# Will this change to a Trainium2 kernel pass its check?

The kernel runs 3 model parts in a row (falcon, hunyuan, whisper) on the 8 cores of one Trainium2 chip. It is written with Tile and Bass and kept as a source tree under src/, which a build step joins into one file. The check builds it, runs it in the instruction-level simulator with the race detector on, and compares the outputs with a reference. The source before the change passes.

## The change

~~~diff
--- a/src/common/memory_map.py
+++ b/src/common/memory_map.py
@@ -1,7 +1,7 @@
 from src.common.types import KB
 SBUF_BYTES = 207 * KB + 512
 PHASES = (
-    "f_ln", "f_att0", "f_att1", "f_up0", "f_down0", "f_up1", "f_down1", "f_end",
+    "f_ln", "f_att0", "f_att1", "f_up0", "f_down0", "f_up1", "f_down1", "f_tail", "f_end",
     "h_qkv", "h_att", "h_out", "h_cq", "h_co", "h_norm", "h_up", "h_down",
     "w_self", "w_cross", "w_mlp",
 )
@@ -22,22 +22,24 @@
     "x2_0": (116.5, 4, "f_att1", "f_down0"), "x2_1": (120.5, 4, "f_att1", "f_end"),
     "xn2": (124.5, 2, "f_att1", "f_up0"), "send2": (126.5, 4, "f_att0", "f_up0"),
     "b_down": (130.5, 2, "f_att1", "f_up0"), "b_o": (196.5, 2, "f_att0", "f_up0"),
-    "w_up0": (132.5, 16, "f_att0", "f_up1"), "w_up1": (0, 16, "f_up0", "f_up1"), "w_down": (16, 32, "f_up0", "f_down1"),
+    "w_up0": (132.5, 16, "f_att0", "f_up1"), "w_up1": (0, 16, "f_up0", "f_up1"), "w_down": (16, 32, "f_up0", "f_tail"),
     "h2_0": (172.5, 16, "f_att1", "f_up0"), "h2_1": (52.5, 16, "f_up0", "f_up1"),
-    "hid_0": (188.5, 8, "f_up0", "f_down0"), "hid_1": (68.5, 8, "f_up1", "f_down1"),
+    "hid_0": (188.5, 8, "f_up0", "f_down0"), "hid_1": (68.5, 8, "f_up1", "f_tail"),
     "stage": (76.5, 16, "f_down0", "f_end"), "parts": (94.5, 16, "f_down0", "f_end"),
-    "rows": (148.5, 16, "f_down0", "f_end"), "sum4": (168.5, 8, "f_down0", "f_end"),
+    "rows": (148.5, 16, "f_down0", "f_end"), "sum4": (168.5, 8, "f_down0", "f_tail"),
 }
 HUNYUAN = {
     "x_lo": (176.5, 11, "f_down0", "h_qkv"), "x_hi": (52.5, 5.5, "f_down1", "h_qkv"), "x_own": (124.5, 2.75, "f_down0", "h_out"),
     "w_q": (48, 3.78125, "f_down1", "h_qkv"), "w_k": (11, 3.78125, "f_down1", "h_qkv"), "w_v": (188.5, 3.78125, "f_down1", "h_qkv"),
     "w_mod01": (127.25, 11, "f_down1", "f_down1"), "w_mod2": (140.75, 5.5, "f_down1", "h_qkv"),
-    "b_qkv": (58, 1.03125, "f_down1", "h_qkv"), "keep": (194, 4.5, "f_down1", "h_down"), "heads": (110.5, 8.09375, "f_down1", "h_att"),
+    "b_qkv": (118.625, 1.03125, "f_down1", "h_qkv"), "keep": (194, 4.5, "f_down1", "h_down"), "heads": (110.5, 8.09375, "f_down1", "h_att"),
     "xh": (0, 11, "f_down1", "h_qkv"), "hT": (16, 16.5, "f_end", "h_qkv"),
-    "zn": (36, 2.75, "f_end", "h_out"), "z": (43.5, 4.125, "f_end", "h_out"), "text": (127.25, 13.5, "h_qkv", "h_out"),
+    "zn": (36, 2.75, "f_end", "h_out"), "z": (43.5, 4.125, "f_end", "h_out"), "text": (127.25, 13.5, "f_tail", "h_out"),
     "pt": (176.5, 13.5, "h_att", "h_att"), "mix": (190, 2.0625, "h_att", "h_att"),
     "Kall": (94.25, 8, "h_qkv", "h_co"), "Vall": (102.25, 5.5625, "h_qkv", "h_co"), "mixg": (78.5, 5.5, "h_qkv", "h_out"),
-    "w_o": (146.25, 30.25, "h_qkv", "h_out"), "w_cq": (0, 30.25, "h_att", "h_cq"), "w_co": (48, 30.25, "h_att", "h_co"),
+    "w_o0": (59, 5.5, "f_tail", "h_out"), "w_o12": (64.5, 11, "f_end", "h_out"), "w_o34": (164.5, 11, "f_end", "h_out"),
+    "w_o5": (38.75, 2.75, "f_end", "h_out"), "w_cq": (0, 30.25, "h_att", "h_cq"),
+    "w_co01": (48, 11, "h_att", "h_co"), "w_co2345": (59, 19.25, "h_cq", "h_co"),
     "keep2": (198.5, 5.125, "h_qkv", "h_down"),
     "mixT": (30.5, 2.0625, "h_out", "h_out"), "u": (33, 3, "h_out", "h_out"),
     "xpT": (113.3125, 4.125, "h_out", "h_up"), "x1T": (117.4375, 4.125, "h_out", "h_co"), "x1b": (121.5625, 2.0625, "h_out", "h_cq"),
--- a/src/common/weights.py
+++ b/src/common/weights.py
@@ -5,11 +5,15 @@
 def by_partition(ap):
     return ap.rearrange("(p t) n -> p t n", p=P)
 class Weight:
-    def __init__(self, L, name, n, cols, per=None, region=None, at=0):
-        self.per = per = per or n
-        self.chunks = [
-            (k, L.sb(name, [P, min(per, n - k), cols], BF16, region or name, at + 2 * cols * k)) for k in range(0, n, per)
-        ]
+    def __init__(self, L, name, n, cols, per=None, region=None):
+        self.L, self.name, self.n, self.cols, self.per, self.chunks = L, name, n, cols, per or n, []
+        for place in region if isinstance(region, list) else [(region or name, None)]:
+            self.place(*place)
+    def place(self, region, count=None):
+        first = self.per * len(self.chunks)
+        for k in [*range(first, self.n, self.per)][:count]:
+            shape = [P, min(self.per, self.n - k), self.cols]
+            self.chunks.append((k, self.L.sb(self.name, shape, BF16, region, 2 * self.cols * (k - first))))
     def __getitem__(self, key):
         rows, k, cols = key
         if isinstance(k, slice):
@@ -18,8 +22,8 @@
         return self.chunks[k // self.per][1][rows, k % self.per, cols]
     def tiles(self):
         return [tile for _, tile in self.chunks]
-    def loads(self, src, **how):
-        return [Load(tile, [(tile[:], src[:, k:k + tile.shape[1], :])], **how) for k, tile in self.chunks]
+    def loads(self, src, first=0, **how):
+        return [Load(tile, [(tile[:], src[:, k:k + tile.shape[1], :])], **how) for k, tile in self.chunks[first:]]
 def row_of(ap):
     return ap.rearrange("(o n) -> o n", o=1)
 def rows_of(ap, width=P):
--- a/src/falcon/mlp.py
+++ b/src/falcon/mlp.py
@@ -116,10 +116,10 @@
     if last:
         guest, enter = L.fill.emit, L.arena.enter
         run_steps(
-            (compute, 0), (guest,), (compute, 1), (guest,), (finish, 0), (pass_on, 0), (compute, 2), (guest,), (finish, 1),
-            (pass_on, 1), (compute, 3), (guest,), (compute, 4), (enter, "f_end"),
+            (compute, 0), (guest,), (compute, 1), (guest,), (enter, "f_tail"), (finish, 0), (pass_on, 0), (compute, 2), (guest,),
+            (finish, 1), (pass_on, 1), (compute, 3), (guest,), (compute, 4), (enter, "f_end"),
             (guest,), (finish, 2, True), (pass_on, 2), (guest,), (finish, 3, True), (pass_on, 3), (finish, 4, True), (pass_on, 4),
-            (collect, 1), (collect, 2), (collect, 4),
+            (guest,), (collect, 1), (collect, 2), (collect, 4),
         )
         L.fill.drain()
     else:
--- a/src/hunyuan/layer.py
+++ b/src/hunyuan/layer.py
@@ -3,7 +3,6 @@
 from src.common.elementwise import add, repeated
 from src.common.exchange import gather, send
 from src.common.ordering import run_steps
-from src.common.stream import Gate
 from src.common.types import ACT, ALU, BF16, F32
 from src.common.vectors import Columns
 from src.hunyuan.attn import alloc_attention, early_max, self_attention
@@ -15,7 +14,7 @@
     alloc_ffn, down_finish, down_matmul, gate_rows, own_gate, prepare_up, residual_rows, split_gate, up_first, up_second,
 )
 from src.hunyuan.output import centre, co_part, o_group, residual_base, spread, turn_mix
-from src.hunyuan.plan import first_section, load_down, load_mod345_up, load_o, second_section, text_section
+from src.hunyuan.plan import first_section, late_section, load_co, load_down, load_mod345_up, load_o, second_section, text_section
 from src.hunyuan.qkv import alloc_heads, alloc_qkv_phase, ln_apply, ln_moments, ln_roots, qk_turn, qkv_matmul, qkv_norm, turn_tiles
 from src.hunyuan.vectors import mod_finish, mod_matvec, silu_cond, turn_head_vectors, turn_vectors
 COLS = [slice(128 * j, 128 * j + 128) for j in range(33)]
@@ -30,7 +29,7 @@
     first_section(L, behind=x.tile(0)[:, 0:1])
     alloc_qkv_phase(L)
     alloc_heads(L)
-    for unit in (begin_mod01, mod01, first_rows, finish_mod01, first_tiles, more_tiles):
+    for unit in (begin_mod01, mod01, first_rows, finish_mod01, first_tiles, more_tiles, last_rows):
         host.fill.add(unit, L)
 def begin_mod01(L):
     silu_cond(L)
@@ -41,6 +40,7 @@
     ln_roots(L, 0)
     turn_head_vectors(L)
 def first_rows(L):
+    text_section(L, behind=L.m01[:])
     for tt in range(4):
         ln_apply(L, tt)
 def finish_mod01(L):
@@ -53,6 +53,8 @@
 def more_tiles(L):
     turn_tiles(L, 2, 3)
     qkv_matmul(L, 0)
+def last_rows(L):
+    load_o(L, behind=L.x.tile(5)[:, 1023:1024])
 def mod2(L):
     mod_matvec(L, "mod2", L.wm2, COLS[0:KT], L.part2[:])
     gather(L, L.m2[:], L.part2[:])
@@ -67,24 +69,22 @@
     L.Vall = L.sb("Vall", [128, 8, 2, 2, E + 1], BF16, "Vall")
     L.mixg = Ring(L, "mixg", [HALF, 8, SL], BF16, 2).all()
     L.exchange.open([L.m2, L.Kall, L.Vall, *L.mixg], 5)
-    text_section(L)
-    load_o(L)
+    late_section(L)
     alloc_attention(L)
     L.kc = L.keep("kc", [128, 2, M_TXT], BF16)
     L.vc = L.keep("vc", [128, 2, 2, E + 1], BF16)
     nc.gpsimd.memset(L.vc[:, :, :, E:E + 1], 1.0)
     nc.gpsimd.memset(L.kc[64:128, :, :], 0.0)
     run_steps(
-        (qkv_norm, L, 0), (qkv_matmul, L, 1), (qkv_norm, L, 1), (qk_turn, L, 0), (qkv_matmul, L, 2), (qkv_norm, L, 2), (qk_turn, L, 1),
-        (ln_moments, L, 1, 0, 3), (qkv_matmul, L, 3), (qkv_norm, L, 3), (qk_turn, L, 2), (ln_moments, L, 1, 3), (ln_roots, L, 1),
-        (qk_turn, L, 3), (ln_apply, L, 4), (ln_apply, L, 5), (turn_tiles, L, 4, 5), (mod2, L), (early_max, L, 0), (qkv_matmul, L, 4),
-        (qkv_norm, L, 4), (qkv_matmul, L, 5), (qkv_norm, L, 5), (qk_turn, L, 4), (early_max, L, 1), (qk_turn, L, 5),
+        (qkv_norm, L, 0), (qkv_matmul, L, 1), (ln_moments, L, 1, 0, 3), (qkv_matmul, L, 2), (qkv_norm, L, 1), (qk_turn, L, 0),
+        (ln_moments, L, 1, 3), (ln_roots, L, 1), (qkv_matmul, L, 3), (qkv_norm, L, 2), (ln_apply, L, 4), (ln_apply, L, 5),
+        (qk_turn, L, 1), (turn_tiles, L, 4, 5), (mod2, L), (qkv_norm, L, 3), (qkv_matmul, L, 4), (qk_turn, L, 2), (qk_turn, L, 3),
+        (qkv_matmul, L, 5), (qkv_norm, L, 4), (early_max, L, 0), (qkv_norm, L, 5), (qk_turn, L, 4), (early_max, L, 1), (qk_turn, L, 5),
     )
     self_attention(L, lambda: keep_warm(L, 3, "pv"), lambda: text_turn(L))
 def output(L):
     nc = L.nc
-    gate = Gate(L.tc, "cross_values")
-    second_section(L, gate)
+    second_section(L)
     nc.scalar.preload_act_table_set("natural_log_exp_and_others")
     L.xpT = L.sb("xpT", [128, KT, OWN], F32, "xpT")
     L.x1T = L.sb("x1T", [128, KT, OWN], F32, "x1T")
@@ -101,7 +101,6 @@
     turn_mix(L, 1)
     text_gain(L)
     text_share(L)
-    gate.open(nc.gpsimd, L.Vall[:])
     for g in range(0, KT, 4):
         o_group(L, g)
 def cross(L):
@@ -116,9 +115,11 @@
     L.exchange.open([L.m345, *L.cAll, L.rall, L.x2tok], 6)
     L.x2T = L.xpT
     alloc_cross(L)
+    load_co(L, behind=L.Vall[:])
+    load_mod345_up(L)
     run_steps(
         (cq_group, L, 0), (add_b_co, L), (cq_group, L, 1), (cq_norm, L, 0), (cq_group, L, 2), (cq_norm, L, 1), (cross_scores, L, 0),
-        (cq_group, L, 3), (cq_norm, L, 2), (cross_scores, L, 1), (cross_turn, L, 0), (load_mod345_up, L, L.Vall[:]), (cross_scores, L, 2),
+        (cq_group, L, 3), (cq_norm, L, 2), (cross_scores, L, 1), (cross_turn, L, 0), (cross_scores, L, 2),
         (cross_values, L, 0), (cq_norm, L, 3), (cross_turn, L, 1), (cross_scores, L, 3), (cross_values, L, 1), (cross_turn, L, 2),
         (keep_warm, L, 2, "mix2"), (turn_mix2, L, 0, 5), (cross_values, L, 2), (cross_turn, L, 3), (co_part, L, 0, 5),
         (cross_values, L, 3), (turn_mix2, L, 5, 8), (mod345, L), (co_part, L, 5, 8), (turn_mix2, L, 8, KT), (keep_warm, L, 1, "var"),
--- a/src/hunyuan/plan.py
+++ b/src/hunyuan/plan.py
@@ -28,9 +28,8 @@
         Load(L.memx, [(L.memx[:], by_tile(L.ins["mem"]))]),
         Load(L.wckv, [(L.wckv[:, i, :, :], by_partition(L.ins[n])) for i, n in enumerate(("w_ck", "w_cv"))]),
     ]
-def square(L, name, rows=by_tile):
-    w = Weight(L, name, KT, D, per=2)
-    return w, w.loads(rows(L.ins[name]))
+def square(L, name, region=None):
+    return Weight(L, name, KT, D, per=2, region=region)
 def late_vectors(L):
     ins = L.ins
     L.late_rows = Rows(L.cols, L.keep("late_rows", [83, 128], BF16), tuple(COLUMNS))
@@ -55,19 +54,26 @@
     L.stream.section("hunyuan_first", [
         cond_row(L), m01, [w_q, w_v], [*mod01_bias(L), *head_vectors(L)], m2, [w_k, *qkv_bias(L)],
     ], behind=behind)
-def text_section(L):
-    L.stream.section("hunyuan_text", [text(L), late_vectors(L)])
-def load_o(L):
-    L.wo, loads = square(L, "w_o", by_partition)
-    L.stream.plain("hunyuan_o", loads)
-def second_section(L, gate):
-    L.wcq, cq = square(L, "w_cq")
-    L.wco, co = square(L, "w_co")
-    L.stream.section("hunyuan_second", [cq, co[:4], gate, co[4:]])
-def load_mod345_up(L, behind):
+def text_section(L, behind):
+    L.wo = square(L, "w_o", [("w_o0", 1)])
+    L.stream.section("hunyuan_text", [text(L), L.wo.loads(by_partition(L.ins["w_o"]))], behind=behind)
+def load_o(L, behind):
+    L.wo.place("w_o12", 2)
+    L.wo.place("w_o34", 2)
+    L.wo.place("w_o5")
+    L.stream.plain("hunyuan_o", L.wo.loads(by_partition(L.ins["w_o"]), 1), behind)
+def late_section(L):
+    L.stream.section("hunyuan_late", [late_vectors(L)])
+def second_section(L):
+    L.wcq, L.wco = square(L, "w_cq"), square(L, "w_co", [("w_co01", 2)])
+    L.stream.section("hunyuan_second", [L.wcq.loads(by_tile(L.ins["w_cq"])), L.wco.loads(by_tile(L.ins["w_co"]))])
+def load_co(L, behind):
+    L.wco.place("w_co2345")
+    L.stream.plain("hunyuan_co", L.wco.loads(by_tile(L.ins["w_co"]), 2), behind)
+def load_mod345_up(L):
     L.wm345, m345 = w_mod(L, 3 * D, 3 * D, "w_mod345")
     L.wup = Weight(L, "w_up", KT, HID, per=3)
-    L.stream.plain("w_mod345", [*m345, *L.wup.loads(by_tile(L.ins["w_up"]))], behind)
+    L.stream.plain("w_mod345", [*m345, *L.wup.loads(by_tile(L.ins["w_up"]))])
 def load_down(L, behind):
     L.wdn = Weight(L, "w_down", HT, D, per=2)
     L.stream.plain("hunyuan_down", L.wdn.loads(by_tile(L.ins["w_down"])), behind)
~~~

## Review

The change moves weight regions, adds phase f_tail, and replaces a gate by behind-loads. Which of the source files holds the arena?

~~~text
$ wc -l src/*
     1 src/NAME
   206 src/build.py
    54 src/common/arena.py
    26 src/common/constants.py
    14 src/common/elementwise.py
    88 src/common/exchange.py
    45 src/common/handover.py
    17 src/common/matmul.py
    95 src/common/memory_map.py
    18 src/common/mlp.py
    41 src/common/norms.py
    28 src/common/ordering.py
    12 src/common/ownership.py
    29 src/common/pipeline.py
    46 src/common/program.py
    19 src/common/show_map.py
    13 src/common/softmax.py
    61 src/common/stream.py
    15 src/common/types.py
    31 src/common/vectors.py
    26 src/common/weights.py
   101 src/falcon/attention.py
    23 src/falcon/config.py
    93 src/falcon/layer.py
    59 src/falcon/ln1.py
   135 src/falcon/mlp.py
    88 src/falcon/oproj.py
    66 src/falcon/plan.py
    84 src/falcon/qkv.py
    47 src/falcon/tables.py
    60 src/falcon/traffic.py
    74 src/falcon/weave.py
    80 src/hunyuan/attn.py
    21 src/hunyuan/config.py
   116 src/hunyuan/cross.py
   162 src/hunyuan/layer.py
   108 src/hunyuan/mlp.py
    57 src/hunyuan/output.py
    73 src/hunyuan/plan.py
    83 src/hunyuan/qkv.py
    47 src/hunyuan/vectors.py
    12 src/main.py
    41 src/schedule.py
    34 src/whisper/config.py
    71 src/whisper/constants.py
   120 src/whisper/cross_attn.py
    83 src/whisper/cross_kv.py
    72 src/whisper/layer.py
    59 src/whisper/layernorm.py
    41 src/whisper/mlp.py
    60 src/whisper/plan.py
    83 src/whisper/self_attn.py
  3138 total
~~~

The change edits region offsets and phases in src/common/memory_map.py. Which regions exist, and with which offsets, sizes and phase spans?

~~~text
$ cat -n src/common/memory_map.py | sed -n '1,80p'
1	from src.common.types import KB
2	SBUF_BYTES = 207 * KB + 512
3	PHASES = (
4	    "f_ln", "f_att0", "f_att1", "f_up0", "f_down0", "f_up1", "f_down1", "f_end",
5	    "h_qkv", "h_att", "h_out", "h_cq", "h_co", "h_norm", "h_up", "h_down",
6	    "w_self", "w_cross", "w_mlp",
7	)
8	class Region:
9	    def __init__(self, lo, size, first, last):
10	        self.lo, self.size, self.used = int(lo), int(size), 0
11	        self.first, self.last = PHASES.index(first), PHASES.index(last)
12	def regions_of(layer, table):
13	    return {f"{layer}.{name}": Region(lo * KB, size * KB, first, last) for name, (lo, size, first, last) in table.items()}
14	FALCON = {
15	    "w_q": (0, 8, "f_ln", "f_att1"), "w_k": (8, 8, "f_ln", "f_att1"), "w_v": (16, 8, "f_ln", "f_att1"),
16	    "qk": (24, 8, "f_ln", "f_att1"), "v": (32, 4.5, "f_ln", "f_att1"), "alibi": (36.5, 16, "f_ln", "f_att1"),
17	    "w_o": (52.5, 64, "f_ln", "f_att1"),
18	    "early": (116.5, 32, "f_ln", "f_ln"),
19	    "neg": (148.5, 12, "f_ln", "f_att1"), "weights": (160.5, 6, "f_ln", "f_att1"), "wT": (166.5, 6, "f_ln", "f_att1"),
20	    "hag01": (172.5, 16, "f_ln", "f_att0"), "hag2": (188.5, 8, "f_ln", "f_att1"),
21	    "ln": (196.5, 2, "f_ln", "f_ln"), "keep": (198.5, 7.5, "f_ln", "f_end"),
22	    "x2_0": (116.5, 4, "f_att1", "f_down0"), "x2_1": (120.5, 4, "f_att1", "f_end"),
23	    "xn2": (124.5, 2, "f_att1", "f_up0"), "send2": (126.5, 4, "f_att0", "f_up0"),
24	    "b_down": (130.5, 2, "f_att1", "f_up0"), "b_o": (196.5, 2, "f_att0", "f_up0"),
25	    "w_up0": (132.5, 16, "f_att0", "f_up1"), "w_up1": (0, 16, "f_up0", "f_up1"), "w_down": (16, 32, "f_up0", "f_down1"),
26	    "h2_0": (172.5, 16, "f_att1", "f_up0"), "h2_1": (52.5, 16, "f_up0", "f_up1"),
27	    "hid_0": (188.5, 8, "f_up0", "f_down0"), "hid_1": (68.5, 8, "f_up1", "f_down1"),
28	    "stage": (76.5, 16, "f_down0", "f_end"), "parts": (94.5, 16, "f_down0", "f_end"),
29	    "rows": (148.5, 16, "f_down0", "f_end"), "sum4": (168.5, 8, "f_down0", "f_end"),
30	}
31	HUNYUAN = {
32	    "x_lo": (176.5, 11, "f_down0", "h_qkv"), "x_hi": (52.5, 5.5, "f_down1", "h_qkv"), "x_own": (124.5, 2.75, "f_down0", "h_out"),
33	    "w_q": (48, 3.78125, "f_down1", "h_qkv"), "w_k": (11, 3.78125, "f_down1", "h_qkv"), "w_v": (188.5, 3.78125, "f_down1", "h_qkv"),
34	    "w_mod01": (127.25, 11, "f_down1", "f_down1"), "w_mod2": (140.75, 5.5, "f_down1", "h_qkv"),
35	    "b_qkv": (58, 1.03125, "f_down1", "h_qkv"), "keep": (194, 4.5, "f_down1", "h_down"), "heads": (110.5, 8.09375, "f_down1", "h_att"),
36	    "xh": (0, 11, "f_down1", "h_qkv"), "hT": (16, 16.5, "f_end", "h_qkv"),
37	    "zn": (36, 2.75, "f_end", "h_out"), "z": (43.5, 4.125, "f_end", "h_out"), "text": (127.25, 13.5, "h_qkv", "h_out"),
38	    "pt": (176.5, 13.5, "h_att", "h_att"), "mix": (190, 2.0625, "h_att", "h_att"),
39	    "Kall": (94.25, 8, "h_qkv", "h_co"), "Vall": (102.25, 5.5625, "h_qkv", "h_co"), "mixg": (78.5, 5.5, "h_qkv", "h_out"),
40	    "w_o": (146.25, 30.25, "h_qkv", "h_out"), "w_cq": (0, 30.25, "h_att", "h_cq"), "w_co": (48, 30.25, "h_att", "h_co"),
41	    "keep2": (198.5, 5.125, "h_qkv", "h_down"),
42	    "mixT": (30.5, 2.0625, "h_out", "h_out"), "u": (33, 3, "h_out", "h_out"),
43	    "xpT": (113.3125, 4.125, "h_out", "h_up"), "x1T": (117.4375, 4.125, "h_out", "h_co"), "x1b": (121.5625, 2.0625, "h_out", "h_cq"),
44	    "cross": (30.5, 17.4375, "h_cq", "h_norm"), "w_mod345": (127.25, 16.5, "h_cq", "h_co"), "w_up": (146.25, 16.5, "h_cq", "h_up"),
45	    "qc": (78.5, 3, "h_cq", "h_co"), "cT": (81.5, 2.0625, "h_cq", "h_norm"), "x2rows": (83.5625, 2.75, "h_cq", "h_up"),
46	    "rall": (86.3125, 3, "h_cq", "h_up"), "x2tok": (89.3125, 2.0625, "h_cq", "h_down"), "cAll": (176.5, 16.5, "h_cq", "h_up"),
47	    "gate": (0, 5.5, "h_co", "h_norm"), "w_down": (5.5, 16.5, "h_norm", "h_down"), "hid": (22, 9, "h_up", "h_down"),
48	    "part": (31, 8.25, "h_down", "h_down"), "u3": (39.25, 4.5, "h_up", "h_up"), "xb": (45.5, 2.0625, "h_up", "h_up"),
49	    "t4": (39.25, 5.5, "h_down", "h_down"), "o": (44.75, 0.75, "h_down", "h_down"),
50	    "recv": (48, 16.5, "h_up", "h_down"), "outg": (64.5, 13.75, "h_up", "h_down"),
51	}
52	WHISPER = {
53	    "x": (162.75, 2.75, "h_up", "w_self"), "rows": (165.5, 4, "h_up", "w_mlp"),
54	    "w_k": (91.5, 6.25, "h_up", "w_self"), "w_v": (97.75, 6.25, "h_up", "w_self"), "w_q": (104, 6.25, "h_up", "w_self"),
55	    "gb_a": (110.25, 2.5, "h_up", "w_self"), "gb_cm": (142.5, 2.5, "h_up", "w_self"), "w_o": (138.75, 3.75, "h_up", "w_self"),
56	    "w_ck": (117.5, 6.25, "h_up", "w_cross"), "mem": (123.75, 15, "h_up", "w_cross"),
57	    "w_cq": (146.25, 6.25, "h_down", "w_cross"), "w_cv": (152.5, 6.25, "h_down", "w_cross"), "w_co": (158.75, 3.75, "h_down", "w_cross"),
58	    "w_up": (176.5, 12.5, "h_down", "w_mlp"), "w_down": (48, 12.5, "w_self", "w_mlp"),
59	    "memT": (0, 15, "w_self", "w_cross"), "Vaug": (15, 7.5, "w_self", "w_cross"), "KTp": (22.5, 4.5, "w_self", "w_cross"),
60	    "act_self": (78.5, 8.25, "h_down", "w_self"),
61	    "rec": (27, 15.75, "w_self", "w_mlp"), "act": (60.5, 18, "w_self", "w_mlp"), "act2": (78.5, 3.5, "w_cross", "w_mlp"),
62	    "pT": (189, 5.75, "w_cross", "w_cross"),
63	    "const": (169.5, 2.5, "h_up", "w_mlp"), "keep": (194.75, 3, "w_self", "w_mlp"),
64	}
65	PROGRAM = {"const": (206, 1.5, "f_ln", "w_mlp")}
66	REGIONS = {
67	    **regions_of("falcon", FALCON), **regions_of("hunyuan", HUNYUAN), **regions_of("whisper", WHISPER), **regions_of("program", PROGRAM),
68	}
69	PSUM = {
70	    "falcon": {"acc": (0, 1), "s": (2, 3, 4), "pt": (5, 6), "o": (7,), "mlp": (0, 2, 1, 3), "sum": (7, 6), "warm": (7,)},
71	    "hunyuan": {
72	        "cond": (5,), "mod01": (6,), "heads": (7,), "mod2": (7,), "warm": (7,),
73	        "ln": (0, 1, 2), "qk": (3, 4), "v": (5, 6), "turn": (7,),
74	        "early_max": ((4, 6, 7), (0, 1, 2)), "late_max": ((3, 5, 4), (0, 1, 5)), "max": (0, 1), "scores": (2, 4), "row": (7,), "pv": (6,),
75	        "text": (0, 1), "text_kv": (4, 5), "late_vectors": (6,), "residual": (1, 2), "mix": (3,), "text_gain": (6,), "o": (0, 1, 2),
76	        "cq": (0, 1), "rms": (2,), "cross": (3, 4, 7, 3, 0, 1, 4, 7), "turn_p": (5,), "cross_pv": (6,), "mix2": (2,),
77	        "co": (0, 1, 7), "mod345": (3,), "mean": (3,), "gate": (5, 6, 5), "var": (4,), "bias_up": (7,),
78	        "up": (0, 1, 2, 3, 4, 5), "rows": (6, 7), "down": ((0, 1, 2), (3, 4, 5)), "sum": (0,),
79	    },
80	    "whisper": {"k0": (0,), "k1": (1,), "k2": (2,), "t0": (3,), "S0": (4,), "S0a": (4,), "S0b": (5,), "S1": (6,), "S1a": (6,), "S1b": (7,)},
~~~

The map gave regions and phases of all layers. How does the arena turn phases into allocations?

~~~text
$ cat -n src/common/arena.py | sed -n '1,54p'
1	from src.common.memory_map import PHASES, REGIONS, check_map
2	from src.common.types import KB, P, bytes_of
3	BANK_BYTES = 2048
4	class Arena:
5	    def __init__(self, tc, stack):
6	        check_map()
7	        self.sbuf = stack.enter_context(tc.sbuf_pool(name="arena", bufs=1))
8	        self.psum = stack.enter_context(tc.psum_pool(name="banks", bufs=1))
9	        self.serial = 0
10	        self.enter(PHASES[0])
11	    def enter(self, first, last=None):
12	        self.now = PHASES.index(first), PHASES.index(last or first)
13	    def unique(self, name):
14	        self.serial += 1
15	        return f"{name}_{self.serial}"
16	    def tile(self, name, shape, dtype, region, at=0):
17	        r, need = REGIONS[region], bytes_of(shape, dtype)
18	        assert at % 32 == 0 and at + need <= r.size, f"{name}: {at} + {need} bytes do not fit into {region} ({r.size})"
19	        assert r.first <= self.now[1] and self.now[0] <= r.last, f"{name}: {region} does not live in {PHASES[self.now[0]]}"
20	        r.used = max(r.used, at + need)
21	        return self.sbuf.tile(shape, dtype, name=self.unique(name), offset=r.lo + at)
22	    def bank(self, name, shape, dtype, bank):
23	        assert shape[0] <= P and BANK_BYTES * bank + bytes_of(shape, dtype) <= 8 * BANK_BYTES, (name, shape, bank)
24	        return self.psum.tile(shape, dtype, name=self.unique(name), offset=BANK_BYTES * bank)
25	    def close(self):
26	        slack = {name: (r.size, r.used) for name, r in REGIONS.items() if r.size - r.used >= KB}
27	        assert not slack, f"(bytes, used): {slack}"
28	class Shelf:
29	    def __init__(self, L, *regions):
30	        self.L, self.used = L, dict.fromkeys(regions, 0)
31	    def take(self, size):
32	        region = next((r for r, used in self.used.items() if used + size <= self.L.size_of(r)), None)
33	        assert region, f"no {size} bytes left in {self.used}"
34	        at, self.used[region] = self.used[region], self.used[region] + size
35	        return region, at
36	    def tile(self, name, shape, dtype):
37	        return self.L.sb(name, shape, dtype, *self.take(bytes_of(shape, dtype)))
38	    def ring(self, name, shape, dtype, n):
39	        return Ring(self.L, name, shape, dtype, n, *self.take(n * bytes_of(shape, dtype)))
40	class Ring:
41	    def __init__(self, L, name, shape, dtype, n, region=None, at=0):
42	        self.L, self.name, self.shape, self.dtype = L, name, shape, dtype
43	        self.n, self.region, self.at, self.turn = n, region or name, at, 0
44	    def next(self):
45	        at, self.turn = self.at + self.turn % self.n * bytes_of(self.shape, self.dtype), self.turn + 1
46	        return self.L.sb(self.name, self.shape, self.dtype, self.region, at)
47	    def all(self):
48	        return [self.next() for _ in range(self.n)]
49	class BankRing:
50	    def __init__(self, L, use, shape, dtype):
51	        self.L, self.use, self.shape, self.dtype, self.turn = L, use, shape, dtype, 0
52	    def next(self):
53	        i, self.turn = self.turn % len(self.L.banks(self.use)), self.turn + 1
54	        return self.L.bank(self.use, self.shape, self.dtype, i)
~~~

The run order gives early_max 0 before qkv_norm 5 in the change, and src/common/memory_map.py line 74 puts early_max on banks 4, 6, 7 first, while qk is 3, 4 and v is 5, 6. Which banks do qkv_matmul and qkv_norm take for each tile?

~~~text
$ cat -n src/hunyuan/qkv.py | sed -n '1,80p'
1	from src.common.arena import BankRing, Ring, Shelf
2	from src.common.elementwise import add
3	from src.common.matmul import accumulate, contract, turn_blocks
4	from src.common.norms import head_roots, normalise, rsqrt, scale_groups, scale_heads, turn_groups
5	from src.common.ordering import scoped
6	from src.common.types import ACT, BF16, F32, P
7	from src.hunyuan.config import D, E, KT, NT, SL, T
8	GROUPS = (
9	    (range(0, 4), [(D // 4 * i, D // 4 * (i + 1)) for i in range(4)]),
10	    (range(4, 6), [(0, 512), (1024, D), (512, 768), (768, 1024)]),
11	)
12	def alloc_qkv_phase(L):
13	    L.xn, L.acc, L.qk_z, L.qk_roots = {}, {}, {}, {}
14	    L.ln_stats = [L.keep("ln_stats", [P, len(tts), 27]) for tts, _ in GROUPS]
15	    L.st = {tt: stats[:, i, :] for stats, (tts, _) in zip(L.ln_stats, GROUPS) for i, tt in enumerate(tts)}
16	    L.xh = Ring(L, "xh", [P, D], BF16, 4)
17	    L.z = Ring(L, "z", [P, 4, E], F32, 3)
18	    L.zn = Ring(L, "zn", [P, 4, E], BF16, 4)
19	    L.squares = L.kept.ring("squares", [P, E], BF16, 2)
20	    L.square_sums = L.kept.ring("square_sums", [P, 4], F32, 4)
21	    L.ln_banks = BankRing(L, "ln", [P, 1024], BF16)
22	    L.qk_banks = BankRing(L, "qk", [P, 2, SL], F32)
23	    L.v_banks = BankRing(L, "v", [P, SL], F32)
24	    L.turn_banks = BankRing(L, "turn", [P, 4, P], BF16)
25	def alloc_heads(L):
26	    nc, heads = L.nc, Shelf(L, "heads")
27	    L.qT, L.kT = heads.tile("qT", [P, 2, T], BF16), heads.tile("kT", [P, 2, T], BF16)
28	    L.V = heads.tile("V", [P, NT, 2, E + 1], BF16)
29	    nc.gpsimd.memset(L.qT[64:128, :, :], 0.0)
30	    nc.gpsimd.memset(L.kT[64:128, :, :], 0.0)
31	    nc.gpsimd.memset(L.kT[96:97, :, :], 1.0)
32	    nc.gpsimd.memset(L.V[:, :, :, E:E + 1], 1.0)
33	@scoped
34	def ln_moments(L, group, first=0, last=4):
35	    tts, parts = GROUPS[group]
36	    for i in range(first, last):
37	        for tt in tts:
38	            L.nc.vector.bn_stats(L.st[tt][:, 6 * i:6 * i + 6], L.x.tile(tt)[:, slice(*parts[i])])
39	    if last == len(parts):
40	        for tt in tts:
41	            L.nc.vector.bn_aggr(L.st[tt][:, 24:26], L.st[tt][:, 0:24])
42	@scoped
43	def ln_roots(L, group):
44	    stats = L.ln_stats[group]
45	    rsqrt(L.nc, stats[:, :, 26], stats[:, :, 25], L.eps)
46	@scoped
47	def ln_apply(L, tt):
48	    st = L.st[tt]
49	    L.xn[tt] = L.xh.next()
50	    normalise(L.nc, L.xn[tt][:], L.x.tile(tt), st[:, 24:25], st[:, 26:27])
51	@scoped
52	def turn_tiles(L, *tts):
53	    width = P * len(tts)
54	    view = lambda bank: bank[:, 0:4 * width].rearrange("p (k c) -> p k c", c=width)
55	    groups = [(view(L.ln_banks.next()), act, range(k, min(k + 4, KT))) for k, act in ((0, False), (4, True), (8, False))]
56	    turn_groups(L, groups, lambda k: [L.xn[tt][:, k::KT] for tt in tts])
57	    cols = slice(P * tts[0], P * tts[0] + width)
58	    scale, shift = (lambda k: L.mod01[:, KT + k:KT + k + 1]), (lambda k: L.mod01[:, k:k + 1])
59	    scale_groups(L, groups, lambda k: L.hT[:, k, cols], scale, shift)
60	@scoped
61	def qkv_matmul(L, tt):
62	    nc = L.nc
63	    qk, v = L.acc[tt] = L.qk_banks.next(), L.v_banks.next()
64	    for k in range(KT):
65	        h = L.hT[:, k, P * tt:P * tt + P]
66	        accumulate(nc, [(qk[:, i, :], h, L.wqkv[i][:, k, :], i == 0 and k == 0, k == KT - 1) for i in range(2)])
67	        contract(nc, v[:], [(h, L.wqkv[2][:, k, :])], opens=k == 0, closes=k == KT - 1)
68	@scoped
69	def qkv_norm(L, tt):
70	    nc, (qk, v) = L.nc, L.acc[tt]
71	    z = L.qk_z[tt] = L.z.next()
72	    by_head = lambda ap: ap.rearrange("p (a e) -> p a e", e=E)
73	    add(nc, z[:], qk[:].rearrange("p a (h e) -> p (a h) e", e=E), by_head(L.bqkv[:, 0:2 * SL]))
74	    add(nc, L.V[:, tt, :, 0:E], by_head(v[:]), by_head(L.bqkv[:, 2 * SL:3 * SL]))
75	    L.qk_roots[tt] = head_roots(L, z[:], L.squares, L.square_sums)
76	@scoped
77	def qk_turn(L, tt):
78	    nc, bank, zn = L.nc, L.turn_banks.next(), L.zn.next()
79	    scale_heads(nc.vector, zn[:], L.qk_z[tt][:], L.qk_roots[tt])
80	    turn_blocks(L, bank[0:E], [zn[:, i, :] for i in range(4)])
~~~

Which banks and q, k tiles does early_max use?

~~~text
$ cat -n src/hunyuan/attn.py | sed -n '1,80p'
1	from src.common.arena import BankRing, Ring
2	from src.common.matmul import contract
3	from src.common.ordering import run_steps, scoped
4	from src.common.ownership import heads_to_tokens
5	from src.common.softmax import divide_by_sum, negated_max
6	from src.common.types import ACT, ALU, BF16, F32, NB, P
7	from src.hunyuan.config import E, NT, SL, T
8	Q = T // 2
9	class Unit:
10	    def __init__(self, L, half, head, mix):
11	        self.half, self.head, self.mix, self.neg = half, head, mix, L.neg.next()
12	def alloc_attention(L):
13	    L.max_banks = BankRing(L, "max", [P, NB], F32)
14	    L.score_banks = BankRing(L, "scores", [P, 2, NB], F32)
15	    L.pt = Ring(L, "pt", [P, NT, Q], BF16, 3)
16	    L.mix = Ring(L, "mix", [P, 3, SL], BF16, 2)
17	    L.neg = L.kept.ring("neg", [P, 3, 2], F32, 4)
18	    L.neg_bf = L.kept.ring("neg_bf", [P, 3], BF16, 4)
19	    L.rec = L.kept.ring("rec", [P, 3], F32, 2)
20	    mixes = [L.mix.next() for _ in range(2)]
21	    L.units = [Unit(L, half, head, mixes[half]) for half in range(2) for head in range(2)]
22	def maxima(L, n, part, i, bank=None):
23	    u, cut = L.units[n], 512 if n < 2 else 384
24	    keys = slice(cut, T) if part else slice(0, cut)
25	    bank = bank or L.max_banks.next()
26	    scores = bank[:, 0:keys.stop - keys.start]
27	    q0 = Q * u.half + P * i
28	    contract(L.nc, scores, [(L.qT[:, u.head, q0:q0 + P], L.kT[:, u.head, keys])])
29	    negated_max(L.nc, u.neg[:, i, part:part + 1], scores)
30	def max_row(L, n):
31	    nc, u, row, neg = L.nc, L.units[n], L.bank("row", [P, Q], F32), L.neg_bf.next()
32	    nc.vector.tensor_tensor(neg[:], u.neg[:, :, 0], u.neg[:, :, 1], ALU.min)
33	    for i in range(3):
34	        contract(nc, row[96:97, P * i:P * i + P], [(neg[:, i:i + 1], L.ident[:])])
35	    nc.scalar.copy(L.qT[96:97, u.head, Q * u.half:Q * u.half + Q], row[96:97, :])
36	def exp_scores(L, n, k):
37	    u, bank = L.units[n], L.score_banks.next()
38	    if k == 0:
39	        u.pt = L.pt.next()
40	    for j in range(2):
41	        keys = slice(P * (2 * k + j), P * (2 * k + j) + P)
42	        contract(L.nc, bank[:, j, 0:Q], [(L.kT[:, u.head, keys], L.qT[:, u.head, Q * u.half:Q * u.half + Q])])
43	    L.nc.scalar.activation(u.pt[:, 2 * k:2 * k + 2, :], bank[:, :, 0:Q], ACT.Exp)
44	def weigh_values(L, n, i):
45	    u = L.units[n]
46	    if i == 0:
47	        u.pv = L.bank("pv", [P, 3, E + 1], F32)
48	    contract(L.nc, u.pv[:, i, :], [(u.pt[:, k, P * i:P * i + P], L.V[:, k, u.head, :]) for k in range(NT)])
49	    if i == 2:
50	        cols = slice(E * u.head, E * u.head + E)
51	        divide_by_sum(L.nc, u.mix[:, :, cols], u.pv[:, :, 0:E], u.pv[:, :, E], L.rec.next()[:])
52	@scoped
53	def early_max(L, n):
54	    for i in range(3):
55	        maxima(L, n, 0, i, L.bank("early_max", [P, NB], F32, (n, i)))
56	@scoped
57	def self_attention(L, second, last):
58	    def E_(n, k):
59	        exp_scores(L, n, k)
60	    def V(n, i):
61	        weigh_values(L, n, i)
62	    def M(n, part, i):
63	        maxima(L, n, part, i)
64	    def R(n):
65	        max_row(L, n)
66	    def X(half):
67	        heads_to_tokens(L, L.mixg[half][:], L.units[2 * half].mix[:], alone=half == 1)
68	    for n in range(2):
69	        for i in range(3):
70	            maxima(L, n, 1, i, L.bank("late_max", [P, NB], F32, (n, i)))
71	        if n == 0:
72	            second()
73	            R(0)
74	    run_steps(
75	        (E_, 0, 0), (R, 1), (M, 2, 0, 0), (E_, 0, 1), (M, 2, 1, 0), (M, 2, 0, 1), (E_, 0, 2), (M, 2, 1, 1), (M, 2, 0, 2),
76	        (E_, 1, 0), (M, 2, 1, 2), (V, 0, 0), (R, 2), (M, 3, 0, 0), (E_, 1, 1), (V, 0, 1), (M, 3, 1, 0), (M, 3, 0, 1),
77	        (E_, 1, 2), (M, 3, 1, 1), (V, 0, 2), (M, 3, 0, 2), (E_, 2, 0), (M, 3, 1, 2), (V, 1, 0), (R, 3),
78	        (E_, 2, 1), (V, 1, 1), (E_, 2, 2), (V, 1, 2), (X, 0),
79	        (E_, 3, 0), (V, 2, 0), (E_, 3, 1), (V, 2, 1), (E_, 3, 2), (last,), (V, 2, 2), (V, 3, 0), (V, 3, 1), (V, 3, 2), (X, 1),
80	    )
~~~

Arena lines 16 to 24 showed each region tile as an sbuf pool tile with a fixed offset, and an assertion on the phase. The map lines of src/common/memory_map.py ended at line 80 of 95, before check_map. Which overlaps does check_map refuse, and how are phases compared?

~~~text
$ cat -n src/common/memory_map.py | sed -n '80,95p'
80	    "whisper": {"k0": (0,), "k1": (1,), "k2": (2,), "t0": (3,), "S0": (4,), "S0a": (4,), "S0b": (5,), "S1": (6,), "S1a": (6,), "S1b": (7,)},
81	}
82	INTERLEAVED = ((("falcon", ("mlp",)), ("hunyuan", ("cond", "mod01", "heads"))),)
83	def check_map():
84	    names = list(REGIONS)
85	    for i, a in enumerate(names):
86	        ra = REGIONS[a]
87	        assert ra.lo % 32 == 0 and ra.lo + ra.size <= SBUF_BYTES, a
88	        for b in names[i + 1:]:
89	            rb = REGIONS[b]
90	            together = ra.first <= rb.last and rb.first <= ra.last
91	            shared = ra.lo < rb.lo + rb.size and rb.lo < ra.lo + ra.size
92	            assert not (together and shared), f"{a} and {b} overlap"
93	    banks = lambda layer, uses: {b for use in uses for b in PSUM[layer][use]}
94	    for host, guest in INTERLEAVED:
95	        assert not banks(*host) & banks(*guest), f"{host} and {guest} share a bank"
~~~

Qkv lines 22, 23 and 63 take banks 4 and 6 for odd tiles, and attn line 55 takes them for early_max 0, which the change places between qkv_matmul 5 and qkv_norm 5. check_map does not test banks within a layer. How does L.bank index the table?

~~~text
$ cat -n src/common/program.py | sed -n '1,46p'
1	from src.common.arena import Arena, Shelf
2	from src.common.constants import Constants
3	from src.common.exchange import Exchange
4	from src.common.memory_map import PSUM, REGIONS
5	from src.common.ordering import Fill
6	from src.common.pipeline import Pipelines
7	from src.common.stream import Stream
8	from src.common.types import F32
9	class Tenant:
10	    def __init__(self, name, arena):
11	        self.name, self.arena = name, arena
12	    def sb(self, name, shape, dtype, region, at=0):
13	        return self.arena.tile(name, shape, dtype, f"{self.name}.{region}", at)
14	    def size_of(self, region):
15	        return REGIONS[f"{self.name}.{region}"].size
16	    def banks(self, use):
17	        return PSUM[self.name][use]
18	    def bank(self, use, shape, dtype, i=0):
19	        at = self.banks(use)[i] if isinstance(i, int) else self.banks(use)[i[0]][i[1]]
20	        return self.arena.bank(f"{self.name}_{use}", shape, dtype, at)
21	class Program(Tenant):
22	    def __init__(self, tc, ins, outs, stack):
23	        stack.enter_context(tc.manual_schedule())
24	        super().__init__("program", Arena(tc, stack))
25	        self.tc, self.nc, self.ins, self.outs = tc, tc.nc, ins, outs
26	        self.exchange, self.stream, self.pipelines = Exchange(tc), Stream(tc), Pipelines(tc)
27	        self.constants, self.core_ids = Constants(self), {}
28	    def close(self):
29	        self.arena.close()
30	        self.stream.close(self.ins)
31	    def core_id(self, engine):
32	        if engine not in self.core_ids:
33	            self.core_ids[engine] = engine.partition_id()
34	        return self.core_ids[engine]
35	class Layer(Tenant):
36	    def __init__(self, program, name, out):
37	        super().__init__(name, program.arena)
38	        self.program, self.tc, self.nc, self.out = program, program.tc, program.nc, out
39	        self.exchange, self.stream, self.pipelines = program.exchange, program.stream, program.pipelines
40	        self.ident, self.ones, self.eps_of = program.constants.ident, program.constants.ones, program.constants.eps
41	        self.core_id = program.core_id
42	        self.ins = {k.removeprefix(name + "_"): v for k, v in program.ins.items() if k.startswith(name + "_")}
43	        self.fill = Fill()
44	        self.kept = Shelf(self, *(k for k in ("keep", "keep2") if f"{name}.{k}" in REGIONS))
45	    def keep(self, name, shape, dtype=F32):
46	        return self.kept.tile(name, shape, dtype)
~~~

The bank clash on banks 4 and 6 hangs on how Tile treats a new tile placed on a tile that is read later. The docs may state what Tile does with slots. Which pages describe tile release, deadlocks of slots and overlapping tiles?

~~~text
$ grep -rnE 'deadlock|overlap|releas' docs
(library or docs, not printed)
~~~

L.bank line 19 indexes a pair, so early_max 0 takes banks 4, 6, 7, and the schedule is manual by program.py line 23. The search pointed to docs/trainium-docs/programming-models/02-tile.md lines 36 to 87. What happens when a hand-placed tile covers one that is read later?

~~~text
$ cat -n docs/trainium-docs/programming-models/02-tile.md | sed -n '34,112p'
(library or docs, not printed)
~~~

The page says a hand-placed tile's first write waits for the last use of earlier tiles on its bytes, so early_max 0 would wait for qkv_norm 5. On which engine does add run?

~~~text
$ grep -rnE . src/common/elementwise.py
1:from src.common.types import ACT, ALU
2:def add(nc, out, a, b):
3:    return nc.vector.tensor_tensor(out, a, b, ALU.add)
4:def sub(nc, out, a, b):
5:    return nc.vector.tensor_tensor(out, a, b, ALU.subtract)
6:def mul(nc, out, a, b):
7:    return nc.vector.tensor_tensor(out, a, b, ALU.mult)
8:def repeated(col, n):
9:    return col.unsqueeze(2).to_broadcast([col.shape[0], col.shape[1], n])
10:def split_bf16(engine, high, low, x):
11:    engine.tensor_copy(high, x)
12:    engine.tensor_tensor(low, x, high, ALU.subtract)
13:def gelu(nc, out, in_, bias):
14:    return nc.scalar.activation(out, in_, ACT.Gelu_apprx_tanh, bias=bias, scale=1.0)
~~~

add and negated_max decide whether a wait of early_max 0 on qkv_norm 5 closes a circle. On which engine does negated_max run?

~~~text
$ grep -rnE . src/common/softmax.py
1:from src.common.elementwise import mul, repeated
2:from src.common.types import ACT, ALU, AXIS
3:def negated_max(nc, out, scores, axes=AXIS.X):
4:    return nc.vector.tensor_reduce(out, scores, axes, ALU.max, negate=True)
5:def divide_by_sum(nc, out, values, sums, inverse):
6:    nc.vector.reciprocal(inverse, sums)
7:    return mul(nc, out, values, repeated(inverse, values.shape[2]))
8:def inverse_by_exp(nc, out, sums):
9:    nc.scalar.activation(out, sums, ACT.Ln)
10:    return nc.scalar.activation(out, out, ACT.Exp, scale=-1.0)
11:def on_diagonal(nc, out, ident, x):
12:    n, heads = x.shape
13:    return mul(nc, out, ident.unsqueeze(1).to_broadcast([n, heads, n]), repeated(x, n))
~~~

Tile by default reorders instructions, while program.py line 23 opens manual_schedule. Which order does the manual schedule keep per engine?

~~~text
$ grep -rnE 'manual_schedule|Manual schedule' docs/trainium-docs/programming-models/02-tile.md
(library or docs, not printed)
~~~

add and negated_max both run on nc.vector, and manual_schedule without engines keeps written order on each engine, so early_max 0 and qkv_norm 5 likely wait on each other. The bank order in attention remains decisive. Does the check on the changed kernel stop on the wait circle?

## Verdict

1. The change moves weight regions, splits the w_o and w_co loads, and reorders attention's steps: qkv_matmul 5, qkv_norm 4, early_max 0, qkv_norm 5.
2. Banks: memory_map.py lines 73 and 74 give qk 3, 4, v 5, 6 and early_max 0 banks 4, 6, 7. BankRing gives tile 5, like every odd tile, banks 4 and 6 (qkv.py line 63, arena.py line 53).
3. Before, early_max 0 stood before qkv_matmul 4 and after qkv_norm 3, so banks 4 and 6 were read out.
4. Now early_max 0's first matmul on bank 4 must wait for the last use of tile 5's qk bank. That is the add of qkv_norm 5 (qkv.py line 73) on nc.vector (elementwise.py line 3).
5. That add is written after early_max 0's negated_max on nc.vector (softmax.py line 4), which waits for that matmul. manual_schedule (program.py line 23) names no engines, so written order holds: vector waits for PE, PE for vector. This is the weightiest risk, and it likely fires as a deadlock.
6. Memory: the offsets checked stay apart, such as b_qkv at 118.625 after heads ends at 118.59375, and w_o34 from f_end after sum4 ends with f_tail. Every pair was not worked through.
7. Stream: the removed gate and the holds on m01, x tile 5 and Vall were not traced on every queue and stay open, weighed lower.

Forecast: deadlock.

## The check

~~~text
tile_stack_falcon_hunyuan_whisper.py: 49 modules, 2976 lines
E   concourse.bass_interp.DeadlockException: Deadlock detected!
E   Tile hunyuan_early_max_548_6949 (needed by I-6950, InstMatmult from src/common/matmul.py:4) is waiting for a slot of tag 'offset=8192 bytes=2048 bufs=1 align_bytes=32' of pool 'banks' (bufs=1); all of that tag's slots are held by hunyuan_qk_540_6898.
E   If the tiles on a line above must be live at the same time, raise bufs= for their tag or give some of them another tag.
E   If tiles on the same bytes must be live at the same time, give one of them other bytes, for example with offset= or a larger ring window.
Core 0 deadlocked waiting for tile slot hunyuan_early_max_548_6949 (space=PSUM, bytes=262144, tag=Some("offset=8192 bytes=2048 bufs=1 align_bytes=32_banks_100")) in I-6950
(cores stuck: [0]; every core's waits and its program are in check.log)
1 failed
~~~

## Finding the cause

The output names hunyuan_early_max_548 waiting for a PSUM slot held by hunyuan_qk_540 at offset 8192, which is bank 4. Which waiting instruction does check.log name for those tiles?

~~~text
$ grep -rnE 'hunyuan_qk_540|hunyuan_early_max_548|hunyuan_v_541' check.log
32363:Core 0 deadlocked waiting for tile slot hunyuan_early_max_548_6949 (space=PSUM, bytes=262144, tag=Some("offset=8192 bytes=2048 bufs=1 align_bytes=32_banks_100")) in instruction I-6950
41509:E   Tile hunyuan_early_max_548_6949 (needed by I-6950, InstMatmult from src/common/matmul.py:4) is waiting for a slot of tag 'offset=8192 bytes=2048 bufs=1 align_bytes=32' of pool 'banks' (bufs=1); all of that tag's slots are held by hunyuan_qk_540_6898.
~~~

The output puts the stop at early_max's matmul on bank 4, as expected from the step order in src/hunyuan/layer.py. Between which steps do early_max 0 and qkv_norm 5 stand?

~~~text
$ cat -n src/hunyuan/layer.py | sed -n '64,90p'
64	def add_b_co(L):
65	    add(L.nc, L.x1T[:], L.x1T[:], repeated(L.cols("b_co", 0, KT), OWN))
66	def attention(L):
67	    nc = L.nc
68	    L.Kall = L.sb("Kall", [128, 8, 2, M_TXT], BF16, "Kall")
69	    L.Vall = L.sb("Vall", [128, 8, 2, 2, E + 1], BF16, "Vall")
70	    L.mixg = Ring(L, "mixg", [HALF, 8, SL], BF16, 2).all()
71	    L.exchange.open([L.m2, L.Kall, L.Vall, *L.mixg], 5)
72	    late_section(L)
73	    alloc_attention(L)
74	    L.kc = L.keep("kc", [128, 2, M_TXT], BF16)
75	    L.vc = L.keep("vc", [128, 2, 2, E + 1], BF16)
76	    nc.gpsimd.memset(L.vc[:, :, :, E:E + 1], 1.0)
77	    nc.gpsimd.memset(L.kc[64:128, :, :], 0.0)
78	    run_steps(
79	        (qkv_norm, L, 0), (qkv_matmul, L, 1), (ln_moments, L, 1, 0, 3), (qkv_matmul, L, 2), (qkv_norm, L, 1), (qk_turn, L, 0),
80	        (ln_moments, L, 1, 3), (ln_roots, L, 1), (qkv_matmul, L, 3), (qkv_norm, L, 2), (ln_apply, L, 4), (ln_apply, L, 5),
81	        (qk_turn, L, 1), (turn_tiles, L, 4, 5), (mod2, L), (qkv_norm, L, 3), (qkv_matmul, L, 4), (qk_turn, L, 2), (qk_turn, L, 3),
82	        (qkv_matmul, L, 5), (qkv_norm, L, 4), (early_max, L, 0), (qkv_norm, L, 5), (qk_turn, L, 4), (early_max, L, 1), (qk_turn, L, 5),
83	    )
84	    self_attention(L, lambda: keep_warm(L, 3, "pv"), lambda: text_turn(L))
85	def output(L):
86	    nc = L.nc
87	    second_section(L)
88	    nc.scalar.preload_act_table_set("natural_log_exp_and_others")
89	    L.xpT = L.sb("xpT", [128, KT, OWN], F32, "xpT")
90	    L.x1T = L.sb("x1T", [128, KT, OWN], F32, "x1T")
~~~

The output says that the tile slot of bank 4 is held when early_max 0 asks for it. Which engines and rings does head_roots, the norm helper used by qkv_norm, use?

~~~text
$ cat -n src/common/norms.py | sed -n '1,41p'
1	from src.common.elementwise import repeated
2	from src.common.matmul import turn
3	from src.common.types import ACT, ALU
4	def row_stats(nc, stats, mv, x):
5	    n, cols = stats.shape[1], x.shape[1] // stats.shape[1]
6	    for i in range(n):
7	        nc.vector.bn_stats(stats[:, i, :], x[:, i * cols:(i + 1) * cols])
8	        yield i
9	    nc.vector.bn_aggr(mv, stats)
10	def moments(nc, stats, mv, x):
11	    for _ in row_stats(nc, stats, mv, x):
12	        pass
13	def rsqrt(nc, out, in_, eps, scale=1.0):
14	    nc.scalar.activation(out, in_, ACT.Ln, bias=eps[0:out.shape[0], 0:1], scale=scale)
15	    return nc.scalar.activation(out, out, ACT.Exp, scale=-0.5)
16	def normalise(nc, out, x, mean, rstd):
17	    return nc.vector.tensor_scalar(out, x, mean, rstd, ALU.subtract, ALU.mult)
18	def scale_shift(nc, out, in_, scale, shift, on_act):
19	    if on_act:
20	        return nc.scalar.activation(out, in_, ACT.Identity, bias=shift, scale=scale)
21	    return nc.vector.tensor_scalar(out, in_, scale, shift, ALU.mult, ALU.add)
22	def turn_groups(L, groups, blocks, by=None):
23	    for bank, _, ks in groups:
24	        for i, k in enumerate(ks):
25	            for j, block in enumerate(blocks(k)):
26	                n = block.shape[0]
27	                turn(L, bank[:, i, n * j:n * j + n], block, by)
28	def scale_groups(L, groups, out, scale, shift):
29	    for bank, on_act, ks in groups:
30	        for i, k in enumerate(ks):
31	            scale_shift(L.nc, out(k), bank[:, i, :], scale(k), shift(k), on_act)
32	def head_roots(L, z, squares, sums):
33	    nc, (rows, heads, width) = L.nc, z.shape
34	    sums = sums.next()[0:rows, 0:heads]
35	    for i in range(heads):
36	        nc.scalar.activation(squares.next()[0:rows, :], z[:, i, :], ACT.Square, accum_out=sums[:, i:i + 1])
37	    rsqrt(nc, sums, sums, L.eps, 1.0 / width)
38	    return sums
39	def scale_heads(engine, out, z, roots):
40	    engine.tensor_tensor(out, z, repeated(roots, z.shape[2]), ALU.mult)
41	    return out
~~~

The log shows the PE matmul I-6950 for hunyuan_early_max_548 waiting for the slot at offset 8192 held by hunyuan_qk_540, and layer.py line 82 puts early_max 0 before qkv_norm 5. Does the kernel pass when qkv_norm 5 comes first?

The message names hunyuan_early_max_548, needed by the matmul I-6950, waiting for the slot at PSUM offset 8192, held by hunyuan_qk_540. With 2048 bytes per bank (arena.py line 3) this is bank 4. qkv_matmul 5 takes the second bank of qk, which is 4, and of v, which is 6 (memory_map.py). Line 82 of the changed src/hunyuan/layer.py writes early_max 0, on banks 4, 6 and 7, before qkv_norm 5, which reads tile 5 out of banks 4 and 6 with vector adds. The negated_max of early_max 0 stands ahead of those adds on the vector engine and needs the matmul, which needs the bank that those adds free. Under manual_schedule neither can go first. The change set it off by moving early_max 0 behind qkv_matmul 5 and ahead of qkv_norm 5.

~~~diff
--- a/src/hunyuan/layer.py
+++ b/src/hunyuan/layer.py
@@ -79,7 +79,7 @@
         (qkv_norm, L, 0), (qkv_matmul, L, 1), (ln_moments, L, 1, 0, 3), (qkv_matmul, L, 2), (qkv_norm, L, 1), (qk_turn, L, 0),
         (ln_moments, L, 1, 3), (ln_roots, L, 1), (qkv_matmul, L, 3), (qkv_norm, L, 2), (ln_apply, L, 4), (ln_apply, L, 5),
         (qk_turn, L, 1), (turn_tiles, L, 4, 5), (mod2, L), (qkv_norm, L, 3), (qkv_matmul, L, 4), (qk_turn, L, 2), (qk_turn, L, 3),
-        (qkv_matmul, L, 5), (qkv_norm, L, 4), (early_max, L, 0), (qkv_norm, L, 5), (qk_turn, L, 4), (early_max, L, 1), (qk_turn, L, 5),
+        (qkv_matmul, L, 5), (qkv_norm, L, 4), (qkv_norm, L, 5), (early_max, L, 0), (qk_turn, L, 4), (early_max, L, 1), (qk_turn, L, 5),
     )
     self_attention(L, lambda: keep_warm(L, 3, "pv"), lambda: text_turn(L))
 def output(L):
~~~

The slot wait on bank 4 should disappear, because the adds of qkv_norm 5 now precede the maxima of early_max 0 on the vector engine. The build likely completes and the outputs likely match; a hidden fault in the moved loads remains possible.

~~~text
tile_stack_falcon_hunyuan_whisper.py: 49 modules, 2976 lines
Relative error of output 0 in the simulator: 4.727e-03
Relative error of output 1 in the simulator: 5.481e-03
Relative error of output 2 in the simulator: 7.037e-03
1 passed
~~~

## Why

In src/hunyuan/layer.py the change writes early_max 0 after qkv_matmul 5 and before qkv_norm 5. Tile 5's qk result lies in PSUM bank 4, the first bank that early_max 0 takes. The matmul of early_max 0 there needs the slot held by hunyuan_qk_540, as the build's deadlock message says. The add of qkv_norm 5 that reads this result is on nc.vector, written behind the negated_max that needs the matmul, so under manual_schedule the two wait on each other. Writing qkv_norm 5 before early_max 0, with nothing else altered, made the check pass.

In the source before the change and in the version that passed, each qkv_matmul of an odd tile written before early_max 0 had its qkv_norm written before early_max 0 too; in the version that failed, tile 5's came after it.

Read before the verdict: src/common/memory_map.py:1-80, src/common/arena.py:1-54, src/hunyuan/qkv.py:1-80, src/hunyuan/attn.py:1-80, src/common/memory_map.py:80-95, src/common/program.py:1-46, docs/trainium-docs/programming-models/02-tile.md:34-112.
